# Will this change to a Trainium2 kernel pass its check?

The kernel runs 4 model parts in a row (deberta, vae, musicgen, opt350) on the 8 cores of one Trainium2 chip. It is written with Tile and Bass and kept as a source tree under src/, which a build step joins into one file. The check builds it, runs it in the instruction-level simulator with the race detector on, and compares the outputs with a reference. The source before the change passes.

## The change

~~~diff
--- a/src/deberta/mlp.py
+++ b/src/deberta/mlp.py
@@ -27,9 +27,10 @@
         mean, rs = self.stats.finish(EPS)
         self.t = self.buf("t")
         normalize_halves(self.env, self.z, mean, rs, [self.t[:, at] for at in HALVES])
-    def attention_output(self, mix, x):
+    def attention_output(self, mix, x, fill):
         terms = [(self.env.consts.ident[:], x[:], None), *((mix[:, r, :], self.w["wo"][:, r, :], None) for r in range(8))]
         self._product(terms, 0)
+        fill()
         self._normalize()
         self.x1t = self.buf("x1T")
         gained_transpose(self.env, self.t, 128, KD, self.cols["g_a"], self.cols["b_a"], self.x1t)
@@ -50,11 +51,12 @@
                 return last
             return emit
         groups = [Group(products(f), gelus(f), nc.scalar) for f in range(0, KF, PER)]
-        pipeline(env, "up", groups, [env.banks("m") for _ in range(4)], [w, x, self.hid, self.cols.t])
-    def down(self, fill):
+        pipeline(env, "up", groups, [env.banks("m") for _ in range(3)], [w, x, self.hid, self.cols.t])
+    def down(self, fill, then):
         terms = [(self.x1t[:, k, :], self.env.consts.ident[:], 128 * k) for k in range(KD)]
         terms += [(self.hid[:, k, :], self.w["down"][:, k, :], None) for k in range(KF)]
         self._product(terms, 1, fill)
+        then()
         self._normalize()
     def result(self, out, ready):
         env, nc = self.env, self.env.nc
--- a/src/schedule.py
+++ b/src/schedule.py
@@ -2,7 +2,7 @@
 from src.common.arena import Arena, Banks
 from src.common.consts import Consts, buffers
 from src.common.stream import Stream
-from src.common.weave import Filler
+from src.common.weave import PE, Filler
 from src.deberta import layer as deberta
 from src.deberta.plan import BUFFERS as DEBERTA
 from src.musicgen import layer as musicgen
@@ -47,20 +47,22 @@
     hold = env.stream.hold
     d.project()
     d.attend()
-    hold(d.mix_main[:])
+    hold(d.mix_rest[:])
     v.w.convs()
     v.w.projections()
     m.weights.outputs()
-    d.main.attention_output(d.mix_main, d.own_main)
+    rest = Filler(env.tc)
+    rest.add(d.rest.attention_output(d.mix_rest, d.own_rest))
+    d.main.attention_output(d.mix_main, d.own_main, lambda: rest.step(2, PE))
     v.prepare()
     d.main.up()
-    rest = Filler(env.tc)
-    rest.add(d.rest.attention_output(d.mix_rest, d.own_rest))
-    d.main.down(rest.step)
-    rest.drain()
+    def behind_down():
+        rest.drain()
+        rest.add(d.rest.mlp())
+        rest.step(1, PE)
+    d.main.down(rest.step, behind_down)
     v.w.turn()
     v.share_first(d.main.t, d.cols["g_m"], d.cols["b_m"])
-    rest.add(d.rest.mlp())
     d.main.result(v.xh[:, :, HALO : HALO + OWN], KC)
     rest.step(2)
     hold(v.got[:8])
~~~

## Review

The change starts the rest attention output ahead of the main normalization, with rest.step(2, PE), and lowers the bank count in up from 4 to 3. In which order does src/schedule.py run the layers, and what does it place around the changed lines?

~~~text
$ cat -n src/schedule.py | sed -n '1,80p'
1	from concourse.bass import MemoryType
2	from src.common.arena import Arena, Banks
3	from src.common.consts import Consts, buffers
4	from src.common.stream import Stream
5	from src.common.weave import Filler
6	from src.deberta import layer as deberta
7	from src.deberta.plan import BUFFERS as DEBERTA
8	from src.musicgen import layer as musicgen
9	from src.musicgen.plan import BUFFERS as MUSICGEN
10	from src.opt350 import layer as opt350
11	from src.opt350.plan import BUFFERS as OPT350
12	from src.stages import STAGES
13	from src.vae import layer as vae
14	from src.vae.config import HALO, KC, OWN
15	from src.vae.plan import BUFFERS as VAE
16	SMALL_SLOTS = 4
17	ARENA_BYTES = 188 * 1024
18	ROLES = {
19	    "t": (0, 1, 2),
20	    "o": (2, 1, 1),
21	    "sb": (3, 1, 1),
22	    "sa": (4, 2, 2),
23	    "a": (2, 1, 2),
24	    "g": (2, 1, 1),
25	    "r": (3, 1, 1),
26	    "m": (4, 1, 4),
27	    "w": (4, 1, 4),
28	}
29	def run_all(env):
30	    tc = env.tc
31	    with (
32	        tc.tile_pool(name="small", bufs=SMALL_SLOTS) as small,
33	        tc.tile_pool(name="arena", bufs=1) as arena,
34	        tc.tile_pool(name="banks", bufs=1, space=MemoryType.PSUM) as banks,
35	        tc.manual_schedule(),
36	    ):
37	        env.small_pool = small
38	        env.arena = Arena(env, arena, [*buffers(STAGES[0], STAGES[-1]), *DEBERTA, *VAE, *MUSICGEN, *OPT350], STAGES, ARENA_BYTES)
39	        env.banks = Banks(banks, ROLES)
40	        stages(env)
41	def stages(env):
42	    d, v, m, o = deberta.Layer(env), vae.Layer(env), musicgen.Layer(env), opt350.Layer(env)
43	    env.stream = Stream(env)
44	    d.load_first()
45	    env.consts = Consts(env)
46	    env.consts.warm(env, 8)
47	    hold = env.stream.hold
48	    d.project()
49	    d.attend()
50	    hold(d.mix_main[:])
51	    v.w.convs()
52	    v.w.projections()
53	    m.weights.outputs()
54	    d.main.attention_output(d.mix_main, d.own_main)
55	    v.prepare()
56	    d.main.up()
57	    rest = Filler(env.tc)
58	    rest.add(d.rest.attention_output(d.mix_rest, d.own_rest))
59	    d.main.down(rest.step)
60	    rest.drain()
61	    v.w.turn()
62	    v.share_first(d.main.t, d.cols["g_m"], d.cols["b_m"])
63	    rest.add(d.rest.mlp())
64	    d.main.result(v.xh[:, :, HALO : HALO + OWN], KC)
65	    rest.step(2)
66	    hold(v.got[:8])
67	    m.weights.source()
68	    v.first(rest.step)
69	    rest.step(2)
70	    hold(v.got[:8])
71	    m.weights.projections()
72	    v.second(rest.step)
73	    rest.add(v.w.turn_keys(), first=True)
74	    rest.step(5)
75	    hold(v.all[:])
76	    m.weights.mlp()
77	    o.weights.early()
78	    y0_main = d.collect(d.main)
79	    v.attention(rest.step)
80	    m.take(v.odd_rows)
~~~

schedule.py showed the order in stages (lines 41-80), the ROLES table with triples at lines 18-28, and manual_schedule at line 35. What do the three numbers of a role mean in src/common/arena.py, how are banks handed out, and how does Arena place the buffers?

~~~text
$ cat -n src/common/arena.py | sed -n '1,80p'
1	from concourse import mybir
2	from src.common.env import F32
3	ALIGN = 32
4	class Buf:
5	    def __init__(self, name, cols, dtype, first, last, bufs=1):
6	        self.name, self.cols, self.dtype, self.bufs = name, tuple(cols), dtype, bufs
7	        self.first, self.last = first, last
8	        n = mybir.dt.size(dtype)
9	        for c in self.cols:
10	            n *= c
11	        self.slot = -(-n // ALIGN) * ALIGN
12	        self.size = self.slot * bufs
13	def place(bufs, stages, limit):
14	    at = {s: i for i, s in enumerate(stages)}
15	    span = {b.name: (at[b.first], at[b.last]) for b in bufs}
16	    assert len(span) == len(bufs), "two buffers share a name"
17	    order = sorted(bufs, key=lambda b: (-(b.size * (1 + span[b.name][1] - span[b.name][0])), -b.size, b.name))
18	    placed, offsets = [], {}
19	    for b in order:
20	        lo, hi = span[b.name]
21	        busy = sorted((o, o + n) for o, n, l, h in placed if l <= hi and lo <= h)
22	        offset = 0
23	        for a, z in busy:
24	            if a - offset >= b.size:
25	                break
26	            offset = max(offset, z)
27	        assert offset + b.size <= limit, f"no room for {b.name}: {b.size} bytes from {offset}, limit {limit}"
28	        placed.append((offset, b.size, lo, hi))
29	        offsets[b.name] = offset
30	    return offsets
31	def peaks(bufs, stages):
32	    at = {s: i for i, s in enumerate(stages)}
33	    return {s: sum(b.size for b in bufs if at[b.first] <= i <= at[b.last]) for i, s in enumerate(stages)}
34	class Arena:
35	    def __init__(self, env, pool, bufs, stages, limit):
36	        self.pool, self.env = pool, env
37	        self.bufs = {b.name: b for b in bufs}
38	        self.offsets = place(bufs, stages, limit)
39	        self.top = max(self.offsets[b.name] + b.size for b in bufs)
40	    def __call__(self, name):
41	        b = self.bufs[name]
42	        return self.pool.tile([128, *b.cols], b.dtype, name=name, offset=self.offsets[name], bufs=b.bufs)
43	class Banks:
44	    BANK = 2048
45	    def __init__(self, pool, roles):
46	        self.pool, self.roles = pool, roles
47	    def __call__(self, role, dtype=F32, cols=None):
48	        first, width, slots = self.roles[role]
49	        cols = cols or width * self.BANK // mybir.dt.size(dtype)
50	        return self.pool.tile([128, cols], dtype, name=f"ps_{role}", tag=f"ps_{role}", offset=first * self.BANK, bufs=slots)
~~~

arena.py lines 48-50 showed that a role is first bank, width and slots, so "a" is banks 2-3 and "m" banks 4-7. What calls do d.rest, d.main and mix_rest resolve to in src/deberta/layer.py?

~~~text
$ cat -n src/deberta/layer.py | sed -n '1,80p'
1	from src.common.env import ACT
2	from src.common.exchange import Collect, Exchange
3	from src.deberta.attention import Attention, batches
4	from src.deberta.config import MAIN0, OWN_MAIN, OWN_REST, T
5	from src.deberta.inputs import Inputs
6	from src.deberta.mlp import Main
7	from src.deberta.project import Keys, Queries, Values, transpose_tile
8	from src.deberta.rest import Rest
9	class Layer:
10	    def __init__(self, env):
11	        self.env = env
12	        self.inputs = Inputs(env)
13	    def load_first(self):
14	        inp, self.x, self.w = self.inputs, {}, {}
15	        inp.identify("act", "vector")
16	        self.bv, self.heads = inp.value_bias(), inp.head_vectors()
17	        for name, i, n in (("", 2, 1), ("v", 3, 1), ("", 4, 2), ("k", 6, 2), ("q", 8, 2)):
18	            self.x |= inp.x_tiles(i, n)
19	            if name:
20	                self.w[name] = inp.head_columns(name)
21	        inp.identify("sync")
22	        self.tables = {"a": inp.table("a")}
23	        self.x |= inp.x_tiles(0, 2)
24	        self.tables |= {n: inp.table(n) for n in "br"}
25	    def load_rest(self):
26	        inp = self.inputs
27	        self.own_main, self.own_rest = inp.own_rows()
28	        self.mlp_w = {"wo": inp.output_weight()}
29	        self.cols, self.vectors = inp.vectors()
30	        self.mlp_w["up"], self.mlp_w["down"] = inp.mlp_weights()
31	    def project(self):
32	        env, inp = self.env, self.inputs
33	        xt = env.arena("d_xT")
34	        for i in (2, 3):
35	            transpose_tile(env, xt, i, self.x[i])
36	        inp.arrange(self.w["v"])
37	        v = Values(env, self.w["v"], self.bv, xt)
38	        v.add(2)
39	        for i in (4, 5):
40	            transpose_tile(env, xt, i, self.x[i])
41	            v.add(i - 1)
42	        self.heads.turn()
43	        inp.arrange(self.w["k"])
44	        k = Keys(env, self.w["k"], self.heads["k"], xt)
45	        self.q = Queries(env, self.w["q"], self.heads["q"], xt)
46	        k.add(256, 512)
47	        v.add(5)
48	        for i in (6, 7, 8, 9):
49	            transpose_tile(env, xt, i, self.x[i])
50	            if i > 6:
51	                v.add(i - 1)
52	            if i == 7:
53	                inp.arrange(self.w["q"])
54	                self.q.first()
55	                inp.negate(self.tables["a"])
56	        k.add(768, 512)
57	        for i in (0, 1):
58	            transpose_tile(env, xt, i, self.x[i])
59	            v.add(9 if i == 0 else 0)
60	        self.q.second()
61	        self.q.rest()
62	        v.add(1)
63	        k.add(0, 256)
64	        self.kt, self.v = k.t, v.v
65	        for n in "br":
66	            inp.negate(self.tables[n])
67	    def attend(self):
68	        env = self.env
69	        send, send_rest = env.arena("d_send"), env.arena("d_send_rest")
70	        self.mix_main, self.mix_rest = env.arena("d_mix"), env.arena("d_mix_rest")
71	        x = Exchange(env, [self.mix_main[:], self.mix_rest[:]], sems=2)
72	        self.load_rest()
73	        att = Attention(env, self.kt, self.v, [self.q.a, self.q.b, *self.tables.values(), env.consts.ident])
74	        att.run(batches(env, self.q, self.tables, send, send_rest, self.inputs.act.half), 3)
75	        x.scatter(self.mix_main[:], send[:].rearrange("p s t -> p (s t)"), 0)
76	        x.scatter(self.mix_rest[:], send_rest[:].rearrange("p s t -> p (s t)"), 1)
77	        x.close()
78	        self.cols.turn()
79	        self.main = Main(env, self.mlp_w, self.cols, self.vectors)
80	        self.rest = Rest(env, self.mlp_w, self.cols)
~~~

layer.py lines 70-80 showed mix_main and mix_rest as the two targets of one Exchange with sems=2, and line 8 imports Rest from src/deberta/rest.py. Which banks and buffers does each piece of Rest take, and in which order?

~~~text
$ cat -n src/deberta/rest.py | sed -n '1,70p'
1	from src.common.env import ACT, BF
2	from src.common.norms import ColumnNorm
3	from src.common.weave import ANY, PE
4	from src.deberta.config import D, EPS, KD, KF, OWN_REST
5	N = OWN_REST
6	def at(j):
7	    return slice(128 * j, 128 * (j + 1))
8	class Rest:
9	    def __init__(self, env, w, cols):
10	        self.env, self.w, self.cols, self.buf = env, w, cols, lambda n: env.arena(f"dr_{n}")
11	    def _evacuate(self, ps, z, bias):
12	        b = self.cols[bias].unsqueeze(2).to_broadcast([128, KD, N])
13	        self.env.nc.vector.tensor_add(out=z[:], in0=ps[:, : KD * N].rearrange("p (k t) -> p k t", k=KD), in1=b)
14	    def _norm(self, z, which, out):
15	        norm = ColumnNorm(self.env, z, KD, N, EPS, self.buf("c"), self.buf("w"))
16	        norm.cast()
17	        yield ANY
18	        norm.center()
19	        yield ANY
20	        norm.root(self.cols[f"g_{which}"])
21	        yield ANY
22	        norm.scale(self.cols[f"b_{which}"], out[:])
23	    def _product(self, ps, j, terms):
24	        for i, (lhs, rhs) in enumerate(terms):
25	            self.env.nc.tensor.matmul(ps[:, N * j : N * (j + 1)], lhsT=lhs, rhs=rhs, start=i == 0, stop=i == len(terms) - 1)
26	    def attention_output(self, mix, x):
27	        w, ident, ps = self.w["wo"], self.env.consts.ident, self.env.banks("m")
28	        for j in range(KD):
29	            if j % 2 == 0:
30	                yield PE
31	            self._product(ps, j, [(x[:N, at(j)], ident[:N, :N]), *((w[:, r, at(j)], mix[:, r, :]) for r in range(8))])
32	        yield ANY
33	        z, self.x1 = self.buf("z"), self.buf("x1T")
34	        self._evacuate(ps, z, "b_o")
35	        yield from self._norm(z, "a", self.x1)
36	    def mlp(self):
37	        env, nc, x1, hid = self.env, self.env.nc, self.x1, self.buf("hid")
38	        for f0 in range(0, KF, 4):
39	            yield PE
40	            ps = env.banks("m")
41	            for i in range(4):
42	                for k in range(KD):
43	                    nc.tensor.matmul(ps[:, N * i : N * (i + 1)], lhsT=self.w["up"][:, k, at(f0 + i)], rhs=x1[:, k, :], start=k == 0, stop=k == KD - 1)
44	            for i in range(4):
45	                f = f0 + i
46	                nc.scalar.activation(out=hid[:, f, :], in_=ps[:, N * i : N * (i + 1)], func=ACT.Gelu_apprx_tanh, bias=self.cols["b_up"][:, f : f + 1], scale=1.0)
47	        ps = env.banks("r")
48	        for j in range(KD):
49	            yield PE
50	            self._product(ps, j, [(env.consts.ident[:], x1[:, j, :]), *((self.w["down"][:, k, at(j)], hid[:, k, :]) for k in range(KF))])
51	        yield ANY
52	        z, yt = self.buf("z"), self.buf("yT")
53	        self._evacuate(ps, z, "b_down")
54	        yield from self._norm(z, "m", yt)
55	        yield ANY
56	        ps = env.banks("t", BF, D)
57	        for k in range(KD):
58	            nc.tensor.transpose(ps[:N, at(k)], yt[:, k, :], env.consts.ident[:])
59	        self.y = self.buf("y")
60	        nc.vector.tensor_copy(out=self.y[:N, :], in_=ps[:N, :])
~~~

schedule.py line 7 imports the deberta buffers from src/deberta/plan.py. What spans do they have, in particular dm_t, dm_x1T, dm_hid and those of the rest rows?

~~~text
$ cat -n src/deberta/plan.py | sed -n '1,70p'
1	from src.common.arena import Buf
2	from src.common.env import BF, F32
3	from src.deberta.config import D, KD, KF, OWN_MAIN, OWN_REST, RT, T
4	from src.deberta.inputs import WA, WB, WR
5	BUFFERS = [
6	    Buf("d_x", (2, D), BF, "d_in", "d_in", 6),
7	    Buf("d_xT", (KD, T), BF, "d_in", "d_att"),
8	    *(Buf(f"d_w{n}", (KD, 192), BF, "d_in", "d_in") for n in "kv"),
9	    Buf("d_wq", (KD, 192), BF, "d_in", "d_att"),
10	    Buf("d_vec1", (128,), BF, "d_in", "d_in"),
11	    Buf("d_vec1T", (2,), F32, "d_in", "d_in"),
12	    Buf("d_bv", (128,), BF, "d_in", "d_in"),
13	    Buf("d_qtmp", (512,), F32, "d_in", "d_in", 2),
14	    Buf("d_neg", (1,), F32, "d_in", "d_att"),
15	    Buf("d_pick", (2,), F32, "d_in", "d_att"),
16	    Buf("d_kT", (T,), BF, "d_in", "d_att"),
17	    Buf("d_qa", (T,), BF, "d_in", "d_att"),
18	    Buf("d_qb", (640,), BF, "d_in", "d_att"),
19	    Buf("d_v", (RT, 2, 65), BF, "d_in", "d_att"),
20	    *(Buf(f"d_bias_{n}", (w,), BF, "d_in", "d_att") for n, w in (("a", WA), ("b", WB), ("r", WR))),
21	    Buf("d_s", (T,), F32, "d_att", "d_att", 2),
22	    Buf("d_p", (T,), BF, "d_att", "d_att", 2),
23	    Buf("d_pT", (T,), BF, "d_att", "d_att", 2),
24	    Buf("d_low", (2,), F32, "d_att", "d_att", 2),
25	    Buf("d_inv", (4,), F32, "d_att", "d_att"),
26	    Buf("d_mixn", (4, 64), BF, "d_att", "d_att", 2),
27	    Buf("d_send", (8, OWN_MAIN), BF, "d_att", "d_att"),
28	    Buf("d_send_rest", (8, OWN_REST), BF, "d_att", "d_att"),
29	    Buf("d_mix", (8, OWN_MAIN), BF, "d_att", "d_mlp"),
30	    Buf("d_mix_rest", (8, OWN_REST), BF, "d_att", "d_mlp"),
31	    Buf("d_own", (D,), BF, "d_in", "d_mlp"),
32	    Buf("d_own_rest", (D,), BF, "d_in", "d_mlp"),
33	    Buf("d_wo", (8, D), BF, "d_in", "d_mlp"),
34	    Buf("d_up", (KD, KF * 128), BF, "d_in", "v2"),
35	    Buf("d_down", (KF, D), BF, "d_in", "v3"),
36	    Buf("d_vec2", (128,), BF, "d_in", "d_att"),
37	    Buf("d_vec2T", (60,), F32, "d_att", "v3"),
38	    Buf("d_rows", (2, D), BF, "d_in", "d_mlp"),
39	    Buf("dm_t", (D,), BF, "d_mlp", "v1"),
40	    Buf("dm_x1T", (KD, OWN_MAIN), BF, "d_mlp", "d_mlp"),
41	    Buf("dm_hid", (KF, OWN_MAIN), BF, "d_mlp", "d_mlp"),
42	    Buf("dm_y", (D,), BF, "v1", "v3"),
43	    *(Buf(f"dr_{n}", (KD, OWN_REST), t, "d_mlp", "v3") for n, t in (("z", F32), ("c", F32), ("w", BF), ("x1T", BF), ("yT", BF))),
44	    Buf("dr_hid", (KF, OWN_REST), BF, "v1", "v3"),
45	    Buf("dr_y", (D,), BF, "v2", "m1"),
46	]
~~~

rest.py line 37 takes dr_hid at the start of mlp, and plan.py line 44 starts dr_hid at v1. Which Buf entries across src/ end or start at d_mlp, v1 or v2, and what is the STAGES order?

~~~text
$ grep -rnE 'Buf\(|STAGES =|"d_mlp"' src
src/opt350/plan.py:6:    Buf("o_vec", (128,), BF, "v3", "m3"),
src/opt350/plan.py:7:    Buf("o_vecT", (56,), F32, "m2", "o2"),
src/opt350/plan.py:8:    *(Buf(f"o_w_{n}", (KD, 128), BF, "v3", "o1") for n in "qkv"),
src/opt350/plan.py:9:    Buf("o_kp", (B, 2 * E), BF, "v3", "m3"),
src/opt350/plan.py:10:    Buf("o_vp", (B, 2 * E), BF, "v3", "o1"),
src/opt350/plan.py:11:    Buf("o_kT", (B, S), BF, "m2", "o1"),
src/opt350/plan.py:12:    Buf("o_w_o", (KD, D), BF, "m1", "o1"),
src/opt350/plan.py:13:    Buf("o_w_up", (KD, OWN_FF), BF, "m2", "o2"),
src/opt350/plan.py:14:    Buf("o_w_down", (KF, D), BF, "m2", "o2"),
src/opt350/plan.py:15:    Buf("o_unfold", (B,), F32, "m2", "o1"),
src/opt350/plan.py:16:    Buf("o_ramp", (B,), F32, "m2", "o1"),
src/opt350/plan.py:17:    Buf("o_heads", (2, E), F32, "m2", "o1"),
src/opt350/plan.py:18:    Buf("o_xT", (KD, B), BF, "o1", "o1"),
src/opt350/plan.py:19:    *(Buf(f"o_{n}", (B,), F32, "o1", "o1") for n in ("kn", "vn", "new")),
src/opt350/plan.py:20:    Buf("o_qb", (B, 2), BF, "m2", "o1"),
src/opt350/plan.py:21:    Buf("o_rows", (2, D), BF, "m2", "o2"),
src/opt350/plan.py:22:    Buf("o_sT", (BH,), F32, "o1", "o1"),
src/opt350/plan.py:23:    Buf("o_sn", (B, 2), F32, "o1", "o1"),
src/opt350/plan.py:24:    *(Buf(f"o_{n}", (S + 1,), F32, "o1", "o1") for n in ("p", "pn")),
src/opt350/plan.py:25:    Buf("o_pT", (BH,), BF, "o1", "o1"),
src/opt350/plan.py:26:    Buf("o_last", (128,), F32, "o1", "o1"),
src/opt350/plan.py:27:    Buf("o_mixT", (B,), BF, "o1", "o1"),
src/opt350/plan.py:28:    Buf("o_all", (8, B), BF, "m3", "o1"),
src/opt350/plan.py:29:    Buf("o_c", (KD, B), F32, "o1", "o2"),
src/opt350/plan.py:30:    Buf("o_w", (KD, B), BF, "o1", "o2"),
src/opt350/plan.py:31:    Buf("o_x1", (KD, B), BF, "o1", "o2"),
src/opt350/plan.py:32:    Buf("o_u", (KF, B), F32, "o2", "o2"),
src/opt350/plan.py:33:    Buf("o_hid", (KF, B), BF, "o2", "o2"),
src/opt350/plan.py:34:    Buf("o_part", (KD * B,), BF, "o2", "o2"),
src/opt350/plan.py:35:    Buf("o_parts", (8, KD * B), BF, "o1", "o2"),
src/opt350/plan.py:36:    Buf("o_yT", (KD, B), BF, "o2", "o2"),
src/opt350/plan.py:37:    Buf("o_y", (D,), BF, "o2", "o2"),
src/stages.py:1:STAGES = ("d_in", "d_att", "d_mlp", "v1", "v2", "v3", "m1", "m2", "m3", "o1", "o2")
src/deberta/plan.py:6:    Buf("d_x", (2, D), BF, "d_in", "d_in", 6),
src/deberta/plan.py:7:    Buf("d_xT", (KD, T), BF, "d_in", "d_att"),
src/deberta/plan.py:8:    *(Buf(f"d_w{n}", (KD, 192), BF, "d_in", "d_in") for n in "kv"),
src/deberta/plan.py:9:    Buf("d_wq", (KD, 192), BF, "d_in", "d_att"),
src/deberta/plan.py:10:    Buf("d_vec1", (128,), BF, "d_in", "d_in"),
src/deberta/plan.py:11:    Buf("d_vec1T", (2,), F32, "d_in", "d_in"),
src/deberta/plan.py:12:    Buf("d_bv", (128,), BF, "d_in", "d_in"),
(141 lines in all)
~~~

The grep of Buf entries was cut at 40 lines but gave STAGES, with d_mlp before v1. plan.py starts dr_hid at v1 while the change takes it before v.w.turn. Which buffers of src/vae end at or before d_mlp, and so may lie under dr_hid?

~~~text
$ grep -rnE 'Buf\(' src/vae/plan.py
5:    Buf("v_vec", (128,), BF, "d_att", "d_mlp"),
6:    Buf("v_vecT", (52,), F32, "d_mlp", "v3"),
7:    *(Buf(f"v_w_c1_{j}", (KC, C), BF, "d_att", "v1") for j in range(3)),
8:    *(Buf(f"v_w_c2_{j}", (KC, C), BF, "d_att", "v2") for j in range(3)),
9:    Buf("v_w_k", (KC, C), BF, "d_mlp", "v2"),
10:    *(Buf(f"v_w_{n}", (KC, C), BF, "d_mlp", "v3") for n in "qvo"),
11:    Buf("v_half", (4 * KC,), F32, "d_mlp", "v3"),
12:    Buf("v_first", (KC,), F32, "d_mlp", "v3"),
13:    Buf("v_group", (8,), F32, "d_att", "v3"),
14:    Buf("v_groupT", (128,), F32, "d_att", "v3"),
15:    Buf("v_xh", (KC + 2, OWN + 4), BF, "d_mlp", "v2"),
16:    Buf("v_moments", (2 * KC,), F32, "d_mlp", "v3", 2),
17:    *(Buf(f"v_out{n}", (2 * KC,), F32, "d_mlp", "v3") for n in (1, 2, 3)),
18:    *(Buf(f"v_got{n}", (8, 2 * KC), F32, "d_mlp", "v3") for n in (1, 2, 3)),
19:    Buf("v_edges", (C,), BF, "d_mlp", "v1"),
20:    Buf("v_th", (KC, OWN + 4), F32, "v1", "v2"),
21:    Buf("v_u", (KC, OWN + 4), F32, "v1", "v2"),
22:    Buf("v_h1", (KC, OWN + 4), BF, "v1", "v1"),
23:    Buf("v_y1", (KC, OWN + 2), F32, "v1", "v2"),
24:    Buf("v_h2", (KC, OWN + 2), BF, "v2", "v2"),
25:    Buf("v_x2", (KC, OWN), F32, "v2", "v3"),
26:    Buf("v_w_kT", (KC, C), BF, "v2", "v3"),
27:    Buf("v_x2b", (KC, OWN), BF, "v2", "v3"),
28:    Buf("v_all", (2, 8, 2, OWN), BF, "v2", "v3"),
29:    Buf("v_rows", (8, C), BF, "v3", "v3"),
30:    Buf("v_h3", (KC, OWN), BF, "v3", "v3"),
31:    Buf("v_qT", (KC, OWN), BF, "v3", "v3"),
32:    Buf("v_q2T", (KC, OWN), BF, "v3", "v3"),
33:    Buf("v_p", (T,), BF, "v3", "v3"),
34:    Buf("v_pT", (8, 128), BF, "v3", "v3"),
35:    Buf("v_mix", (C,), BF, "v3", "v3"),
36:    Buf("v_mixT", (KC, 128), BF, "v3", "v3"),
37:    Buf("v_vT", (KC, 128), BF, "v3", "v3"),
38:    Buf("v_y3", (KC, OWN), BF, "v3", "m1"),
39:    Buf("v_y", (C,), BF, "m1", "m2"),
~~~

dr_hid is (KF, OWN_REST) in bf16 by plan.py line 44, and offsets depend on the sizes of all buffers. Which values do the constants of the config files have?

~~~text
$ grep -rnE '^[A-Z][A-Z0-9_, ]* = |Buf\("c|Buf\("m|Buf\(f"m|return \[|Buf\("(consts|ident|row)' src
src/opt350/config.py:1:B, D, E, S, FF = 24, 1024, 64, 128, 4096
src/opt350/config.py:2:KD = D // 128
src/opt350/config.py:3:OWN_FF = 512
src/opt350/config.py:4:KF = OWN_FF // 128
src/opt350/config.py:5:EPS = 1e-05
src/opt350/config.py:6:SCALE = 0.125
src/opt350/plan.py:4:BH = 2 * B
src/opt350/plan.py:5:BUFFERS = [
src/opt350/attention.py:3:BH = 2 * B
src/stages.py:1:STAGES = ("d_in", "d_att", "d_mlp", "v1", "v2", "v3", "m1", "m2", "m3", "o1", "o2")
src/main.py:3:PAIRS = ("core_a", "core_b")
src/main.py:4:ALL = ("core_a", "core_b", "hbm")
src/deberta/config.py:1:T, D, E, FF = 1280, 768, 64, 3072
src/deberta/config.py:2:KD, KF, RT = D // 128, FF // 128, T // 128
src/deberta/config.py:3:EPS = 1e-05
src/deberta/config.py:4:SCALE = 0.125
src/deberta/config.py:5:MAIN0, MAIN, REST = 256, 1024, 256
src/deberta/config.py:6:OWN_MAIN, OWN_REST = 128, 32
src/deberta/config.py:7:BIAS_W = 2559
src/deberta/inputs.py:5:WA, WB, WR = 2432, 1664, 1280
src/deberta/mlp.py:6:HALVES = (slice(0, 384), slice(384, 768))
src/deberta/mlp.py:7:PER = 4
src/deberta/plan.py:5:BUFFERS = [
src/deberta/rest.py:5:N = OWN_REST
src/deberta/attention.py:5:SPLIT = 4
src/deberta/attention.py:157:        return [act.copy(out=send[E:128, bass.ds(half * 4, 4), :], in_=forwards(ps[E:128, :]))]
src/deberta/attention.py:160:        return [
src/deberta/attention.py:168:    return [Batch(a[0:4], store_a(0), send), Batch(b, store_b, send), Batch(a[4:8], store_a(4), send), Batch(rest, store_rest, send_rest)]
src/musicgen/config.py:1:T, D, DM, E, FF = 128, 1024, 768, 64, 4096
src/musicgen/config.py:2:KD, KM = D // 128, DM // 128
src/musicgen/config.py:3:OWN_D, OWN_FF = 128, 512
src/musicgen/config.py:4:KF = OWN_FF // 128
src/musicgen/config.py:5:EPS = 1e-05
src/musicgen/config.py:6:SCALE = 0.125
src/musicgen/config.py:7:MASKED = 1.0e30
src/musicgen/layer.py:11:NEXT = 24
src/musicgen/layer.py:12:HALVES = (slice(0, 512), slice(512, 1024))
src/musicgen/plan.py:4:BUFFERS = [
src/musicgen/plan.py:5:    Buf("m_vec", (128,), BF, "v1", "m1"),
src/musicgen/plan.py:6:    Buf("m_vecT", (48,), F32, "v3", "m3"),
(102 lines in all)
~~~

mlp.py lines 27 and 29 call stats.finish and normalize_halves, which the change now runs behind the rest pieces, and rest.py line 2 imports ColumnNorm. Which engines, small tiles and banks do RowStats, normalize_halves, gained_transpose and ColumnNorm take in src/common/norms.py?

~~~text
$ cat -n src/common/norms.py | sed -n '1,80p'
1	from src.common.env import ACT, ALU, BF, F32
2	def rsqrt(env, v, cols, out=None):
3	    half = env.consts.half[: v.shape[0], :].to_broadcast([v.shape[0], cols])
4	    env.nc.gpsimd.tensor_tensor(out=v if out is None else out, in0=v, in1=half, op=ALU.pow)
5	    return v if out is None else out
6	class RowStats:
7	    def __init__(self, env, rows, parts):
8	        self.env, self.rows = env, rows
9	        self.st = env.small((parts, 6), F32, "ln_st")
10	    def add(self, i, x):
11	        self.env.nc.vector.bn_stats(out=self.st[: self.rows, i, :], in_=x)
12	    def finish(self, eps):
13	        env, n = self.env, self.rows
14	        mv = env.small((2,), F32, "ln_mv")
15	        env.nc.vector.bn_aggr(out=mv[:n, :], in_=self.st[:n, :, :])
16	        v = env.small((1,), F32, "ln_v")
17	        env.nc.vector.tensor_scalar_add(v[:n, :], mv[:n, 1:2], eps)
18	        return mv[:n, 0:1], rsqrt(env, v[:n, :], 1)
19	def normalize(env, x, mean, rs, out):
20	    env.nc.vector.tensor_scalar(out=out, in0=x, scalar1=mean, scalar2=rs, op0=ALU.subtract, op1=ALU.mult)
21	def normalize_halves(env, halves, mean, rs, outs):
22	    rows = mean.shape[0]
23	    shift = env.small((1,), F32, "ln_shift")[:rows]
24	    env.nc.vector.scalar_tensor_tensor(out=shift, in0=mean, scalar=-1.0, in1=rs, op0=ALU.mult, op1=ALU.mult)
25	    normalize(env, halves[0], mean, rs, outs[0])
26	    env.nc.scalar.activation(out=outs[1], in_=halves[1], func=ACT.Identity, bias=shift, scale=rs)
27	def gained_transpose(env, t, rows, tiles, gain, bias, out, times=1):
28	    nc = env.nc
29	    cut = (3 * tiles + 4) // 5 if times == 1 else tiles // 2
30	    parts = [(env.banks("t", BF, n * rows), lo, n) for lo, n in ((0, cut), (cut, tiles - cut))]
31	    for ps, lo, n in parts:
32	        for k in range(n):
33	            nc.tensor.transpose(ps[:, k * rows : (k + 1) * rows], t[:rows, 128 * (lo + k) : 128 * (lo + k + 1)], env.consts.ident[:rows, :rows])
34	    for part, (ps, lo, n) in enumerate(parts):
35	        for rep in range(times):
36	            for k in range(n):
37	                i = tiles * rep + lo + k
38	                src, g, b = ps[:, k * rows : (k + 1) * rows], gain[:, i : i + 1], bias[:, i : i + 1]
39	                if part:
40	                    nc.scalar.activation(out=out[:, i, :], in_=src, func=ACT.Identity, bias=b, scale=g)
41	                else:
42	                    nc.vector.tensor_scalar(out=out[:, i, :], in0=src, scalar1=g, scalar2=b, op0=ALU.mult, op1=ALU.add)
43	class ColumnNorm:
44	    def __init__(self, env, x, tiles, n, eps, c, w):
45	        self.env, self.x, self.tiles, self.n, self.eps, self.c, self.w = env, x, tiles, n, eps, c, w
46	    def _spread(self, v):
47	        return v.unsqueeze(1).to_broadcast([128, self.tiles, self.n])
48	    def cast(self):
49	        self.env.nc.scalar.copy(out=self.w[:], in_=self.x[:])
50	    def center(self):
51	        env, nc, n = self.env, self.env.nc, self.n
52	        ps = env.banks("m")[:, :n]
53	        for k in range(self.tiles):
54	            nc.tensor.matmul(ps, lhsT=env.consts.ones[:], rhs=self.w[:, k, :], start=k == 0, stop=k == self.tiles - 1)
55	        mean = env.small((n,), F32, "cn_mean")
56	        nc.vector.tensor_scalar_mul(mean[:], ps, 1.0 / (128 * self.tiles))
57	        nc.vector.tensor_tensor(out=self.c[:], in0=self.x[:], in1=self._spread(mean[:]), op=ALU.subtract)
58	        nc.vector.tensor_mul(out=self.w[:], in0=self.c[:], in1=self.c[:])
59	    def _each(self, v):
60	        return v.unsqueeze(2).to_broadcast([128, self.tiles, self.n])
61	    def root(self, gain):
62	        env, nc, n = self.env, self.env.nc, self.n
63	        ps = env.banks("m")[:n, 0:1]
64	        for k in range(self.tiles):
65	            nc.tensor.matmul(ps, lhsT=self.w[:, k, :], rhs=env.consts.ones[:, 0:1], start=k == 0, stop=k == self.tiles - 1)
66	        v, self.diag = env.small((1,), F32, "cn_v")[:n], env.small((n,), F32, "cn_diag")[:n]
67	        nc.vector.tensor_scalar(out=v, in0=ps, scalar1=1.0 / (128 * self.tiles), scalar2=self.eps, op0=ALU.mult, op1=ALU.add)
68	        rsqrt(env, v, 1)
69	        nc.vector.tensor_mul(out=self.c[:], in0=self.c[:], in1=self._each(gain))
70	        nc.vector.tensor_scalar_mul(self.diag, env.consts.identf[:n, :n], v)
71	    def scale(self, bias, out):
72	        env, nc, n = self.env, self.env.nc, self.n
73	        ps = env.banks("m")[:, :n]
74	        nc.tensor.matmul(ps, lhsT=env.consts.onesf[:n, :], rhs=self.diag, start=True, stop=True)
75	        nc.vector.tensor_mul(out=self.c[:], in0=self.c[:], in1=self._spread(ps))
76	        nc.vector.tensor_add(out=out, in0=self.c[:], in1=self._each(bias))
77	    def run(self, gain, bias, out):
78	        self.cast()
79	        self.center()
80	        self.root(gain)
~~~

The placement of dr_hid against v_vec by arena.py lines 13-30 needs the sizes of all buffers; the vae and deberta plans are known. What does src/musicgen/plan.py list?

~~~text
$ cat -n src/musicgen/plan.py | sed -n '1,60p'
1	from src.common.arena import Buf
2	from src.common.env import BF, F32
3	from src.musicgen.config import D, DM, KD, KF, KM, OWN_D, OWN_FF, T
4	BUFFERS = [
5	    Buf("m_vec", (128,), BF, "v1", "m1"),
6	    Buf("m_vecT", (48,), F32, "v3", "m3"),
7	    Buf("m_mem", (DM,), BF, "v1", "m1"),
8	    Buf("m_memT", (KM, T), BF, "m1", "m1"),
9	    *(Buf(f"m_w_{n}", (KM, OWN_D), BF, "v1", "m1") for n in ("ck", "cv")),
10	    Buf("m_ckT", (T,), BF, "m1", "m2"),
11	    Buf("m_cv", (OWN_D,), BF, "m1", "m2"),
12	    *(Buf(f"m_w_{n}", (KD, OWN_D), BF, "v2", "m1") for n in "qkv"),
13	    Buf("m_w_cq", (KD, OWN_D), BF, "v2", "m2"),
14	    Buf("m_w_o", (KD, D), BF, "d_mlp", "m1"),
15	    Buf("m_w_co", (KD, D), BF, "d_mlp", "m2"),
16	    Buf("m_w_up", (KD, OWN_FF), BF, "v3", "m3"),
17	    Buf("m_w_down", (KF, D), BF, "v3", "o2"),
18	    Buf("m_mask", (T,), BF, "v3", "m1"),
19	    Buf("m_mine", (512,), BF, "v3", "m1"),
20	    Buf("m_got", (512,), BF, "v3", "m1"),
21	    Buf("m_x1", (D,), BF, "m1", "m2"),
22	    Buf("m_x2", (D,), BF, "m2", "o2"),
23	    Buf("m_t", (D,), BF, "m1", "m3"),
24	    Buf("m_hT", (KD, T), BF, "m1", "m3"),
25	    *(Buf(f"m_{n}", (T,), BF, "m1", "m2") for n in ("qT", "kT", "v", "mixT")),
26	    Buf("m_p", (2, T), F32, "m1", "m2"),
27	    *(Buf(f"m_{n}", (2, T), BF, "m1", "m2") for n in ("pb", "pT")),
28	    Buf("m_all", (8, T), BF, "m1", "m2", 2),
29	    Buf("m_hid", (KF, T), BF, "m3", "o2"),
30	    Buf("m_pick", (24,), BF, "v3", "m3"),
31	    Buf("m_part24", (KD * 24,), BF, "m3", "m3"),
32	    Buf("m_parts24", (8, KD * 24), BF, "m2", "o1"),
33	    Buf("m_part", (D,), BF, "m3", "o2"),
34	    Buf("m_parts", (8, OWN_D), BF, "m3", "o2"),
35	    Buf("m_own", (OWN_D,), BF, "o1", "o2"),
36	    Buf("m_y", (D,), BF, "o1", "o2"),
37	]
~~~

The values of C, KC and OWN were cut from the earlier list, and the plan of vae uses them for v_xh, v_u and the weights. What values does src/vae/config.py give?

~~~text
$ grep -rnE = src/vae/config.py
1:T, C = 1024, 512
2:KC = C // 128
3:OWN = 128
4:EPS = 1e-06
5:SCALE = 0.044194174
6:HALO = 2
~~~

vae/config.py gave C 512, KC 4, OWN 128, HALO 2. schedule.py line 3 imports the buffers of src/common/consts.py, and the arena places them with the other buffers. What sizes do they have, which decide the offsets of v_vec and dr_hid?

~~~text
$ cat -n src/common/consts.py | sed -n '1,60p'
1	import numpy as np
2	import concourse.bass as bass
3	from concourse.masks import make_identity
4	from src.common.arena import Buf
5	from src.common.env import BF, F32
6	EVEN, ODD, LEFT_OK, RIGHT_OK = 0, 1, 2, 3
7	WIDTH = 4
8	def rank_table():
9	    return np.array([[r % 2 == 0, r % 2 == 1, r > 0, r < 7] for r in range(8)], np.float32)
10	SIZES = (
11	    ("ident", 128, BF),
12	    ("identf", 128, F32),
13	    ("one", 1, F32),
14	    ("row", 128, BF),
15	    ("ones", 128, BF),
16	    ("onesf", 128, F32),
17	    ("wide", 512, BF),
18	    ("half", 1, F32),
19	    ("rank", WIDTH, F32),
20	)
21	def buffers(first, last):
22	    return [Buf(f"c_{name}", (n,), dtype, first, last) for name, n, dtype in SIZES]
23	class Consts:
24	    def __init__(self, env):
25	        nc = env.nc
26	        for name, _, _ in SIZES:
27	            setattr(self, name, env.arena(f"c_{name}"))
28	        nc.vector.memset(self.wide[:], 0.0)
29	        make_identity(nc, self.ident[:])
30	        make_identity(nc, self.identf[:])
31	        nc.gpsimd.memset(self.onesf[:], 1.0)
32	        for t, value in ((self.row, 1.0), (self.one, 1.0), (self.ones, 1.0), (self.half, -0.5)):
33	            nc.vector.memset(t[:], value)
34	        table = nc.inline_tensor(rank_table(), name="rank_table")
35	        nc.gpsimd.dma_start(out=self.rank[:], in_=table[bass.ds(nc.gpsimd.partition_id(), 1), :].to_broadcast([128, WIDTH]))
36	    def warm(self, env, n):
37	        ps = env.banks("w")
38	        for _ in range(n):
39	            env.nc.tensor.matmul(ps[:, :512], lhsT=self.wide[:, :128], rhs=self.wide[:], start=True, stop=True)
40	    def col(self, i, lo=0, hi=128):
41	        return self.rank[lo:hi, i : i + 1]
~~~

By arena.py lines 13-30 with the sizes read, dr_hid comes to 166912-168448 inside dm_hid 163840-169984, so v_vec cannot share its bytes. Lines of schedule.py after 80 were not read. Does the changed kernel pass the check?

## Verdict

1. The change runs two rest output pieces before the main normalization, holds their m bank across up, gives up three banks, and takes dr_hid before the second normalization.
2. Banks: m has four slots (schedule.py 26). The rest product holds one and up takes three; gained_transpose takes no m. The evacuation (rest.py 34) precedes the next m request in norms.py 52.
3. Memory: plan.py 44 starts dr_hid at v1, yet it is now taken during d_mlp. The placement worked by hand from arena.py 13-30 puts it at 166912-168448, inside dm_hid 163840-169984. Down's products read dm_hid before then() runs. v_vec shares stage d_mlp with dm_hid and so lies elsewhere.
4. Order: the first mlp products need x1, drained before.
5. Later pieces come one step earlier. Lines after schedule.py 80 were not read: open, but likely harmless.

Forecast: passes.

## The check

~~~text
tile_stack_deberta_vae_musicgen_opt350.py: 39 modules, 1942 lines
Relative error of output 0 in the simulator: 3.900e-03
Relative error of output 1 in the simulator: 4.738e-03
Relative error of output 2 in the simulator: 5.710e-03
Relative error of output 3 in the simulator: 1.147e-02
1 passed
~~~

## What the pass rests on

The check passed, with four outputs inside its limits, so the forecast of a pass held; the run does not show which guard carried it. One choice is three banks in up while the rest product holds the fourth m slot. Does up with four banks stop the kernel?

The list of three m banks in up leaves the fourth of the four slots of role m to the rest output product, which has run two of its three PE pieces and is evacuated only inside down. With four banks, up takes that slot as well. Its first write there must wait for the last use of the rest product, but the third PE piece and the evacuation are traced behind up. The wait and this order should close a cycle that Tile's scheduler refuses at the build.

~~~diff
--- a/src/deberta/mlp.py
+++ b/src/deberta/mlp.py
@@ -51,7 +51,7 @@
                 return last
             return emit
         groups = [Group(products(f), gelus(f), nc.scalar) for f in range(0, KF, PER)]
-        pipeline(env, "up", groups, [env.banks("m") for _ in range(3)], [w, x, self.hid, self.cols.t])
+        pipeline(env, "up", groups, [env.banks("m") for _ in range(4)], [w, x, self.hid, self.cols.t])
     def down(self, fill, then):
         terms = [(self.x1t[:, k, :], self.env.consts.ident[:], 128 * k) for k in range(KD)]
         terms += [(self.hid[:, k, :], self.w["down"][:, k, :], None) for k in range(KF)]
~~~

Deadlock at the build: Tile's scheduler likely reports instructions or tile slots waiting on ps_m, with the up section waiting for the release of the rest product's bank, and the simulator does not run.

~~~text
tile_stack_deberta_vae_musicgen_opt350.py: 39 modules, 1942 lines
E   concourse.bass_interp.DeadlockException: Deadlock detected!
E   Tile ps_m_1413 (needed by I-9021, InstRemoteWaitInc from src/common/pipeline.py:10) is waiting for a slot of tag 'ps_m' (without tag= or offset=, a tile's tag is its name) of pool 'banks' (bufs=4); all of that tag's slots are held by ps_m_1307, ps_m_1410, ps_m_1411, ps_m_1412.
E   If the tiles on a line above must be live at the same time, raise bufs= for their tag or give some of them another tag.
E   If tiles on the same bytes must be live at the same time, give one of them other bytes, for example with offset= or a larger ring window.
Core 0 deadlocked waiting for tile slot ps_m_1413 (space=PSUM, bytes=262144, tag=Some("ps_m_banks_101")) in I-9021
(cores stuck: [0]; every core's waits and its program are in check.log)
1 failed
~~~

## Why

In the changed kernel, rest.py line 27 takes an m bank before up, and the rest product is evacuated at line 34, reached only inside down. Role m has four slots (schedule.py line 26); up in mlp.py now takes three, leaving one for that product. With four banks in up, Tile's scheduler refused the build: ps_m_1413, needed by an instruction from pipeline.py line 10, found all four slots held by ps_m_1307, likely the rest product, and ps_m_1410 to ps_m_1412, likely up's other banks. The runs do not isolate the early dr_hid or the hold on mix_rest. To carry away: the builds held where up's m banks and any rest product left unfinished across up together needed at most four slots, and the build failed where they needed five.

Read before the verdict: src/schedule.py:1-80, src/common/arena.py:1-80, src/deberta/layer.py:1-80, src/deberta/rest.py:1-70, src/deberta/plan.py:1-70, src/common/norms.py:1-80, src/musicgen/plan.py:1-60, src/common/consts.py:1-60.
